# Will this change to a Trainium2 kernel pass its check?

The kernel runs 4 model parts in a row (aimv2, gmlpb, mamba370, rnnt) on the 8 cores of one Trainium2 chip. It is written with Tile and Bass and kept as a source tree under src/, which a build step joins into one file. The check builds it, runs it in the instruction-level simulator with the race detector on, and compares the outputs with a reference. The source before the change passes.

## The change

~~~diff
--- a/src/aimv2/gates.py
+++ b/src/aimv2/gates.py
@@ -8,7 +8,7 @@
     nc = k.nc
     with section(k, "aimv2_gates"):
         k.stream.take(nc.vector)
-        groups = Groups(k, Ring([(k.bank[b], k.bank[b + 1]) for b in (0, 4, 2)]))
+        groups = Groups(k, Ring([(k.bank[b], k.bank[b + 1]) for b in (0, 6, 2)]))
         def behind(g):
             if g == 0:
                 weights.halves(k)
--- a/src/aimv2/own.py
+++ b/src/aimv2/own.py
@@ -29,7 +29,8 @@
         groups = Groups(k, Ring([(k.bank[4], k.bank[5])]))
         last[0].hold(nc.tensor, last[1])
         made = groups.sums(LAST[0], k["h2T_d"][:])
-        finished(k, "h2T_a", *own.turn((k.bank[7], k.bank[6])))
+        turned = own.turn((k.bank[7], k.bank[6]))
+        finished(k, ["h2T_a", "bank6", "bank7"], *turned)
         nc.scalar.preload_act_table_set(SILU)
         finished(k, "hida_d", (k.dve, groups.out(made, D, k["hida_d"])))
         finished(k, "brow", (k.io[0], rows))
--- a/src/aimv2/project.py
+++ b/src/aimv2/project.py
@@ -21,7 +21,9 @@
             last = nc.tensor.matmul(k.bank[n][0:ABC, :], k["recv1a"][:, h, :], k[f"wo{h // 4}"][:, h % 4, cols], start=h == 0, stop=h == 7)
         c = k.pe(last)
         k.pe.hold(nc.vector, c)
-        k.dve.hold(nc.scalar, k.dve(nc.vector.tensor_tensor(k["x1_0"][:, cols], k.bank[n][0:ABC, :], k["xo_0"][:, cols], ALU.add)))
+        added = k.dve(nc.vector.tensor_tensor(k["x1_0"][:, cols], k.bank[n][0:ABC, :], k["xo_0"][:, cols], ALU.add))
+        finished(k, f"bank{n}", (k.dve, added))
+        k.dve.hold(nc.scalar, added)
         k.act(nc.scalar.activation(k["h2_0"][:, cols], k["x1_0"][:, cols], ACT.Square, scale=1 / 32, accum_out=st[0:ABC, n:n + 1]))
         if n:
             for j in range(2):
--- a/src/schedule.py
+++ b/src/schedule.py
@@ -38,7 +38,8 @@
     dense_out(k)
     exchange.send(k, (k["recv4"][:], k["send4"][:], "R p q l -> S p R q l"))
     arrived = k.nc.gpsimd.tensor_copy(k["ghalf"][0:1, 0:1], k["recv4"][0:1, 0, 0, 0:1])
-    exchange.to_other(k, (k["hidr_d"][:], k["hidp_d"][:]))
+    with k.tc.issue_after(arrived.ins):
+        exchange.to_other(k, (k["hidr_d"][:], k["hidp_d"][:]))
     early = outputs.gather_early(k, arrived)
     sequence(k)
     exchange.send(k, *[(k[f"recv5_{f}"][:], k[f"send5_{f}"][:], "R p S l -> S p R l") for f in range(2)])
~~~

## Review

The change moves a bank pair in gates.py, adds finished records in own.py and project.py, and wraps a send in schedule.py. What does src/schedule.py order around these stages?

~~~text
$ cat -n src/schedule.py | sed -n '1,80p'
1	from src.aimv2 import loads as aimv2_loads
2	from src.aimv2.attention import attention
3	from src.aimv2.dense import dense
4	from src.aimv2.gates import gates
5	from src.aimv2.own import own_tokens
6	from src.common import exchange, outputs
7	from src.gmlpb import loads as gmlpb_loads
8	from src.gmlpb.config import RUN
9	from src.gmlpb.dense_out import dense_out
10	from src.gmlpb.spatial import spatial
11	from src.mamba370 import loads as mamba_loads
12	from src.mamba370.sequence import sequence
13	from src.rnnt.last import last
14	from src.rnnt import loads as rnnt_loads
15	LOADS = [*gmlpb_loads.POSITION, *aimv2_loads.FIRST, *mamba_loads.W_IN[:2], aimv2_loads.DOWN[0][0], *gmlpb_loads.W_IN[:2], *aimv2_loads.DOWN[0][1:],
16	         mamba_loads.W_IN[2], gmlpb_loads.W_IN[2], *gmlpb_loads.W_OUT, aimv2_loads.DOWN[1][0], mamba_loads.W_OUT[2], *aimv2_loads.DOWN[1][1:],
17	         *mamba_loads.W_OUT[:2], *rnnt_loads.GATES[2:], *rnnt_loads.GATES[:2], *rnnt_loads.DENSE]
18	SLOT = [*range(10),
19	        10, 11,
20	        13, 0, 1, 2, 3,
21	        12, 10, 11, 14,
22	        4, 0, 5, 6,
23	        8, 9,
24	        1, 10, 11, 14,
25	        0, 12, 9, 8, 7]
26	def run(k):
27	    attention(k)
28	    turn = "R e S t -> S e R t"
29	    exchange.send(k, (k["recv1a"][:], k["send1a"][:], turn), (k["recv1b"][:], k["send1b"][:], turn))
30	    own_tokens(k)
31	    exchange.to_other(k, *[(k[f"h2P_{s}"][:], k[f"h2T_{s}"][:]) for s in "da"])
32	    gates(k)
33	    exchange.to_other(k, (k["hidr_a"][:], k["hidp_a"][:]))
34	    dense(k)
35	    exchange.send(k, (k["recv2"][:], k["gvn"][:].rearrange("p (s f) -> p s f", s=8), f"R (t q) S f -> S (R t) q f;t={RUN}"))
36	    spatial(k)
37	    exchange.send(k, *[(k[f"recv3_{q}"][:], k[f"send3_{q}"][:], "R f S t -> S f R t") for q in range(2)])
38	    dense_out(k)
39	    exchange.send(k, (k["recv4"][:], k["send4"][:], "R p q l -> S p R q l"))
40	    arrived = k.nc.gpsimd.tensor_copy(k["ghalf"][0:1, 0:1], k["recv4"][0:1, 0, 0, 0:1])
41	    exchange.to_other(k, (k["hidr_d"][:], k["hidp_d"][:]))
42	    early = outputs.gather_early(k, arrived)
43	    sequence(k)
44	    exchange.send(k, *[(k[f"recv5_{f}"][:], k[f"send5_{f}"][:], "R p S l -> S p R l") for f in range(2)])
45	    arrived = k.nc.gpsimd.tensor_copy(k["ghalf"][0:1, 1:2], k["recv5_1"][0:1, 0, 0:1])
46	    with k.tc.issue_after(arrived.ins):
47	        exchange.send(k, *[(k[f"recvb_{i}"][:], k[f"sendb_{i}"][:], "R p S q l -> S p R q l") for i in range(2)])
48	    outputs.store_early(k, *early)
49	    last(k)
50	    outputs.late(k, arrived)
~~~

schedule.py shows attention, own_tokens, gates, dense, and, further down, the hidr_d send at line 41, traced after the gpsimd copy of line 40. How does gates.py use the bank pairs in its ring and what follows in behind?

~~~text
$ cat -n src/aimv2/gates.py | sed -n '1,60p'
1	from src.aimv2.gate_up import FIRST, Groups
2	from src.common import vectors
3	from src.common.dims import ABC, ACT, LN_EXP
4	from src.common.lanes import Ring
5	from src.common.section import behind as ending, finished, section
6	from src.mamba370 import weights
7	def gates(k):
8	    nc = k.nc
9	    with section(k, "aimv2_gates"):
10	        k.stream.take(nc.vector)
11	        groups = Groups(k, Ring([(k.bank[b], k.bank[b + 1]) for b in (0, 4, 2)]))
12	        def behind(g):
13	            if g == 0:
14	                weights.halves(k)
15	            if 1 <= g <= 3:
16	                weights.fold(k, g - 1)
17	            if g == 3:
18	                k.stream.issue("wout1")
19	        own, other = ("h2T_a", "hida_a"), ("h2P_a", "hidp_a")
20	        for g, ((src, out), tiles) in enumerate(((own, FIRST[0]), *((other, tiles) for tiles in FIRST), *((own, tiles) for tiles in FIRST[1:]))):
21	            finished(k, out, (k.dve, groups.out(groups.sums(tiles, k[src][:]), ABC, k[out])))
22	            behind(g)
23	        nc.scalar.preload_act_table_set(LN_EXP)
24	        k.act(nc.scalar.activation(k["hf"][:], k["spread"][:, vectors.A_LOG], ACT.Exp))
25	        weights.tap_diagonals(k)
26	        ending(k)
~~~

The schedule has own_tokens at line 30, a to_other send at line 31 and gates at line 32. Which banks, finished records and waits does src/aimv2/own.py hold?

~~~text
$ cat -n src/aimv2/own.py | sed -n '1,70p'
1	from src.aimv2.gate_up import LAST, Groups
2	from src.aimv2.project import Own
3	from src.common.dims import D, SILU
4	from src.common.lanes import Ring, Steps
5	from src.common.section import behind, finished, section
6	from src.gmlpb import offset
7	from src.gmlpb.loads import constants
8	def own_tokens(k):
9	    nc = k.nc
10	    with section(k, "aimv2_own"):
11	        own = Own(k)
12	        sums = Steps(k)
13	        for h in (1, 0):
14	            for c in range(4):
15	                offset.row_sum(k, sums, 4 * h + c)
16	            k.stream.release(f"wp{h}", *sums.at[f"WS{4 * h + 3}"])
17	        offset.diagonal(k, sums)
18	        k.stream.issue("win2")
19	        rows = constants(k, k.io[0])
20	        own.last_sums()
21	        own.sums(0)
22	        own.last_root()
23	        c = own.sums(1)
24	        finished(k, ["recv1a", "recv1b"], (k.pe, c))
25	        k.stream.issue("down02")
26	        last = own.last_turn(k.bank[6])
27	        finished(k, "h2T_d", last)
28	        own.root()
29	        groups = Groups(k, Ring([(k.bank[4], k.bank[5])]))
30	        last[0].hold(nc.tensor, last[1])
31	        made = groups.sums(LAST[0], k["h2T_d"][:])
32	        finished(k, "h2T_a", *own.turn((k.bank[7], k.bank[6])))
33	        nc.scalar.preload_act_table_set(SILU)
34	        finished(k, "hida_d", (k.dve, groups.out(made, D, k["hida_d"])))
35	        finished(k, "brow", (k.io[0], rows))
36	        behind(k)
~~~

The change records bank{n} in a method of project.py. Which banks does src/aimv2/project.py write and read, and what is n there?

~~~text
$ cat -n src/aimv2/project.py | sed -n '1,60p'
1	from src.common.dims import ABC, ACT, ALU, D
2	from src.common.pe import flip
3	from src.common.norms import rstd
4	from src.common.section import finished
5	from src.common.vectors import column
6	class Own:
7	    def __init__(self, k):
8	        self.k = k
9	    def last_sums(self):
10	        k, nc, st = self.k, self.k.nc, self.k["stats2"]
11	        for h in range(8):
12	            k.stream.ready(nc.tensor, f"wo{h // 4}")
13	            for n in range(2):
14	                last = nc.tensor.matmul(k.bank[2][D * n:D * n + D, :], k["recv1b"][:, h, :], k[f"wo{h // 4}"][:, h % 4, 512 * n:512 * n + 512], start=h == 0, stop=h == 7)
15	        k.pe.hold(nc.vector, k.pe(last))
16	        k.dve.hold(nc.scalar, k.dve(nc.vector.tensor_tensor(k["x1_1"][:], k.bank[2][:], k["xo_1"][:], ALU.add)))
17	        self.squared = k.act(nc.scalar.activation(k["h2_1"][:], k["x1_1"][:], ACT.Square, scale=1 / 32, accum_out=st[:, 4:5]))
18	    def sums(self, n):
19	        k, nc, st, cols = self.k, self.k.nc, self.k["stats2"], slice(512 * n, 512 * n + 512)
20	        for h in range(8):
21	            last = nc.tensor.matmul(k.bank[n][0:ABC, :], k["recv1a"][:, h, :], k[f"wo{h // 4}"][:, h % 4, cols], start=h == 0, stop=h == 7)
22	        c = k.pe(last)
23	        k.pe.hold(nc.vector, c)
24	        k.dve.hold(nc.scalar, k.dve(nc.vector.tensor_tensor(k["x1_0"][:, cols], k.bank[n][0:ABC, :], k["xo_0"][:, cols], ALU.add)))
25	        k.act(nc.scalar.activation(k["h2_0"][:, cols], k["x1_0"][:, cols], ACT.Square, scale=1 / 32, accum_out=st[0:ABC, n:n + 1]))
26	        if n:
27	            for j in range(2):
28	                k.stream.release(f"wo{j}", k.pe, c)
29	        return c
30	    def last_root(self):
31	        k, nc, st = self.k, self.k.nc, self.k["stats2"]
32	        k.act.hold(nc.tensor, self.squared)
33	        c = k.pe(nc.tensor.matmul(k.bank[3][:, 0:1], k["fold"][:], st[:, 4:5], start=True, stop=True))
34	        k.act.hold(nc.vector, rstd(k, st[:, 5:6], k.bank[3][:, 0:1], [(k.pe, c)]))
35	        self.last_scaled = k.dve(nc.vector.tensor_scalar(k["h2_1"][:], k["x1_1"][:], st[:, 5:6], None, ALU.mult))
36	    def last_turn(self, bank):
37	        k, nc = self.k, self.k.nc
38	        k.dve.hold(nc.tensor, self.last_scaled)
39	        view, c = flip(k, bank, k["h2_1"][:], 128, 4)
40	        k.pe.hold(nc.vector, c)
41	        gain = column(k, "aimv2_g_m", 8)
42	        for n in range(2):
43	            tiles = slice(4 * n, 4 * n + 4)
44	            last = nc.vector.tensor_tensor(k["h2T_d"][:, tiles], view[:, :, D * n:D * n + D], gain[:, tiles].unsqueeze(2).to_broadcast([128, 4, D]), ALU.mult)
45	        return k.dve, k.dve(last)
46	    def root(self):
47	        k, nc, dve, st = self.k, self.k.nc, self.k.dve, self.k["stats2"]
48	        k.act.hold(nc.vector)
49	        total = dve(nc.vector.tensor_tensor(st[0:ABC, 2:3], st[0:ABC, 0:1], st[0:ABC, 1:2], ALU.add))
50	        k.act.hold(nc.vector, rstd(k, st[0:ABC, 3:4], st[0:ABC, 2:3], [(dve, total)]))
51	        self.scaled = []
52	        for n in range(2):
53	            cols = slice(512 * n, 512 * n + 512)
54	            self.scaled.append(dve(nc.vector.tensor_scalar(k["h2_0"][:, cols], k["x1_0"][:, cols], st[0:ABC, 3:4], None, ALU.mult)))
55	        finished(k, ["xo_0", "xo_1"], (dve, dve.n))
56	    def turn(self, banks):
57	        k, nc, out, gain = self.k, self.k.nc, [], column(self.k, "aimv2_g_m", 8)
58	        for n, (engine, lane) in enumerate(((nc.scalar, k.act), (nc.vector, k.dve))):
59	            k.dve.hold(nc.tensor, self.scaled[n])
60	            view, c = flip(k, banks[n], k["h2_0"][:, 512 * n:512 * n + 512], ABC, 4)
~~~

Hazards named: bank6 and bank7 of own.turn reused early in gates; bank4 and bank5 left for longer; bank0 and bank1 records; the hidr_d send possibly blocked by, or ordered after, the copy of line 40. What do section and finished do with a name and its recorded ends?

~~~text
$ cat -n src/common/section.py | sed -n '1,60p'
1	from contextlib import contextmanager
2	@contextmanager
3	def section(k, name):
4	    for lane in k.lanes:
5	        lane.restart()
6	    k.stream.restart()
7	    k.used, k.early, done = {}, {}, {}
8	    with k.tc.tile_critical(name=name, done=done):
9	        yield
10	        ends = [(lane, lane.n) for lane in k.lanes if lane.n and lane not in k.loose]
11	        for tensor_name, tensor in k.used.items():
12	            for lane, count in k.early.get(tensor_name, ends):
13	                done.setdefault((lane.sem, count), []).append(tensor[:])
14	        for lane in k.lanes:
15	            if lane.n:
16	                done.setdefault((lane.sem, lane.n), [])
17	    k.used = None
18	def finished(k, names, *at):
19	    last = {}
20	    for lane, count in at:
21	        last[lane] = max(count, last.get(lane, 0))
22	    at = tuple(last.items())
23	    for n in [names] if isinstance(names, str) else names:
24	        k.early[n] = at
25	def behind(k):
26	    t = k["scrap"]
27	    k.dve(k.nc.vector.memset(t[0:1, 0:1], 0.0))
28	    k.act(k.nc.scalar.copy(t[32:33, 0:1], k["eps"][32:33, :]))
29	    if k.pool.n:
30	        k.pool.hold(k.nc.gpsimd)
31	        k.pool(k.nc.gpsimd.memset(t[64:65, 0:1], 0.0))
~~~

section.py lines 10 to 13 release a tensor at its finished entry alone when one exists, otherwise at the ends of the non-loose lanes. So an incomplete list can leave a race, unless another wait covers it. What does the rest of Own.turn return for bank7 and bank6?

~~~text
$ cat -n src/aimv2/project.py | sed -n '56,80p'
56	    def turn(self, banks):
57	        k, nc, out, gain = self.k, self.k.nc, [], column(self.k, "aimv2_g_m", 8)
58	        for n, (engine, lane) in enumerate(((nc.scalar, k.act), (nc.vector, k.dve))):
59	            k.dve.hold(nc.tensor, self.scaled[n])
60	            view, c = flip(k, banks[n], k["h2_0"][:, 512 * n:512 * n + 512], ABC, 4)
61	            k.pe.hold(engine, c)
62	            if engine is nc.vector:
63	                last = engine.tensor_tensor(k["h2T_a"][:, 4:8], view, gain[:, 4:8].unsqueeze(2).to_broadcast([128, 4, ABC]), ALU.mult)
64	            else:
65	                for t in range(4):
66	                    last = engine.activation(k["h2T_a"][:, t], view[:, t], ACT.Copy, scale=gain[:, t:t + 1])
67	            out.append((lane, lane(last)))
68	        return out
~~~

own.py uses bank0, bank1, bank2, bank3, bank6, bank7, bank4 and bank5, and Own.turn ends on act for bank7 and on dve for bank6; both ends are in the record. The fourth part wraps exchange.to_other. What instructions, queues and engines do send and to_other use in src/common/exchange.py?

~~~text
$ cat -n src/common/exchange.py | sed -n '1,60p'
1	from concourse import mybir
2	from concourse.replica_groups import get_cc_xor_peer_info
3	CORES = [list(range(8))]
4	ENGINES = 4 * 16 + 4 * 8
5	def send(k, *moves):
6	    with k.tc.collective(replica_groups=CORES, shared_outs=[m[0] for m in moves], sems=len(moves)) as cc:
7	        for sem, (out, src, pattern) in zip(cc.sems, moves):
8	            pattern, *sizes = pattern.split(";")
9	            how = "rearrange" if "S" in pattern.split("->")[0] else "repeat"
10	            sizes = {name: int(n) for name, n in (s.split("=") for s in sizes)}
11	            count = cc.remote_dma_broadcast_einops(out, src, remote_sem=sem, sizes=sizes or None, **{how: pattern})
12	            cc.wait_inc(sem, count, acquire=[out])
13	def to_first(k, *sets):
14	    with k.tc.collective(replica_groups=CORES, shared_outs=[s[0] for s in sets], sems=len(sets), stream="outputs", alternate_barrier_sems=True) as cc:
15	        for arm in k.tc.SwitchCoreId([mybir.EngineType.Pool], n=128):
16	            rank = arm.logical % 8
17	            peer = get_cc_xor_peer_info(arm.logical, rank, node_id_4=arm.node_id_4)
18	            for sem, (buffer, parts) in zip(cc.sems, sets):
19	                for place, src in parts:
20	                    cc.remote_dma(place(rank), src, remote_sem=sem, pid=peer.peer_pid, routing_id=peer.peer_routing_id, dma_engine_mask=peer.peer_dma_mask)
21	                if rank == 0:
22	                    cc.wait_inc(sem, len(parts) * ENGINES, acquire=[buffer])
23	def to_other(k, *moves):
24	    with k.tc.collective(replica_groups=CORES, shared_outs=[m[0] for m in moves], sems=len(moves), stream="pairs", alternate_barrier_sems=True) as cc:
25	        for arm in k.tc.SwitchCoreId([mybir.EngineType.Pool], n=128):
26	            peer = get_cc_xor_peer_info(arm.logical, 1, node_id_4=arm.node_id_4)
27	            for sem, (out, src) in zip(cc.sems, moves):
28	                cc.remote_dma(out, src, remote_sem=sem, pid=peer.peer_pid, routing_id=peer.peer_routing_id, dma_engine_mask=peer.peer_dma_mask)
29	                cc.wait_inc(sem, peer.peer_dma_mask.bit_count(), acquire=[out])
~~~

to_other uses k.tc.SwitchCoreId (exchange.py line 25), send does not. What do gather_early in src/common/outputs.py and its bodies contain, and do they include to_first with its switch?

~~~text
$ cat -n src/common/outputs.py | sed -n '1,60p'
1	from src.common import exchange
2	from src.common.dims import A, AB, ABC, B, BF16, C, CORES, D, SEQ
3	def _tokens(t, n):
4	    a = lambda g: lambda rank: g[0:480, :].rearrange("(i c j) f -> c i j f", c=CORES, j=SEQ)[rank]
5	    b = lambda g: lambda rank: g[480 + B * rank:480 + B * rank + B, :]
6	    c = lambda g: lambda rank: g[512 + C * rank:512 + C * rank + C, :]
7	    return [(a, t[0:A, :]), (b, t[A:AB, :])] + ([(c, t[AB:ABC, :])] if n == ABC else [])
8	def _last(t):
9	    part = lambda n: lambda g: lambda rank: g[D * rank:D * rank + D, 512 * n:512 * n + 512]
10	    return [(part(n), t[D * n:D * n + D, :]) for n in range(2)]
11	def _halves(t):
12	    part = lambda j: lambda g: lambda rank: g.rearrange("(i c s) f -> c i s f", c=CORES, s=SEQ)[rank][:, :, 256 * j:256 * j + 256]
13	    return [(part(j), t[64 * j:64 * j + A]) for j in range(2)]
14	def gather(k, *sets):
15	    out = [k.nc.dram_tensor(name, [rows, cols], BF16) for name, rows, cols, _ in sets]
16	    exchange.to_first(k, *[(g[:], [(place(g[:]), src) for place, src in parts]) for g, (*_, parts) in zip(out, sets)])
17	    return out
18	def store(k, out, g, cols=512, by=16):
19	    with k.tc.If(k.core == 0):
20	        for c in range(0, g.shape[1], cols) if by else [None]:
21	            to, fro = out, g
22	            if by:
23	                to, fro = (t[:, c:c + cols].rearrange("(a b) f -> b a f", b=by) for t in (to, fro))
24	            k.nc.sync.dma_start(out=to, in_=fro)
25	def gather_early(k, after):
26	    with k.tc.issue_after(after.ins):
27	        return gather(k, ("y1_all", 768, 512, _tokens(k["y1"], ABC)))
28	def store_early(k, y1):
29	    mark = k.nc.dram_tensor("mark", [1, 16], BF16)
30	    with k.tc.issue_after(k.nc.sync.dma_start(out=mark[:, :], in_=k["sendb_0"][0:1, 0, 0, 0:16]).ins):
31	        store(k, k.outs[1], y1[:])
32	def late(k, after):
33	    with k.tc.issue_after(after.ins):
34	        y0, y2, rest, y3 = gather(k, ("y0_all", 768, 1024, _tokens(k["y0_0"], ABC)), ("y2_all", 512, 1024, _tokens(k["y2"], AB)), ("y0_rest", 512, 1024, _last(k["y0_1"])), ("y3_all", 480, 512, _halves(k["y3"])))
35	    store(k, k.outs[0][0:768, :], y0[:])
36	    store(k, k.outs[2], y2[:])
37	    store(k, k.outs[0][768:1280, :], rest[:])
38	    store(k, k.outs[3], y3[:], by=None)
~~~

The gathers in outputs.py lines 26 and 33 wrap to_first with the same SwitchCoreId on Pool inside issue_after, so the block form itself is already in use in the passing source. gates hands its banks to later sections. Which banks does src/aimv2/dense.py touch, and what does it record as finished?

~~~text
$ cat -n src/aimv2/dense.py | sed -n '1,60p'
1	from src.aimv2 import gate_up
2	from src.aimv2.down import first_out, first_sums
3	from src.common.dims import GELU, LN_EXP
4	from src.common.section import behind as ending, finished, section
5	from src.gmlpb import dense_in, offset
6	EARLY = 2
7	def dense(k):
8	    nc = k.nc
9	    with section(k, "aimv2_dense"):
10	        pieces = [(k.bank[6], slice(0, 384)), (k.bank[4], slice(384, 512))]
11	        counts = [first_sums(k, 0, bank, cols=cols) for bank, cols in pieces]
12	        seconds = [k.bank[b] for b in (5, 7, 0)]
13	        dense_in.open_second(k, seconds)
14	        places = [k.bank[b] for b in (1, 2, 3, 6)]
15	        counts += [offset.product(k, i, places[i]) for i in range(3)]
16	        ready = dense_in.norm_in(k, [(lambda i=i, p=p: first_out(k, 0, *p, counts[i]), p[1]) for i, p in enumerate(pieces)], k.bank[4])
17	        nc.scalar.preload_act_table_set(GELU)
18	        k.dve.hold(nc.tensor, ready - 4)
19	        counts.append(offset.product(k, 3, places[3]))
20	        engines = ((nc.scalar, k.act), (nc.vector, k.dve))
21	        added = [offset.product_out(k, i, places[i], counts[2 + i], *engines[i % 2]) for i in range(4)]
22	        finished(k, "goff", *added[2:])
23	        done = dense_in.second_half(k, ready, seconds)
24	        nc.scalar.preload_act_table_set(LN_EXP)
25	        c = dense_in.norm_second(k, done)
26	        ready = dense_in.rstd_second(k, c)
27	        send = dense_in.scale_second(k, ready)
28	        finished(k, "gvn", (k.dve, send))
29	        nc.scalar.preload_act_table_set(GELU)
30	        banks = [k.bank[b] for b in (3, 1, 2)]
31	        for lane, c in added:
32	            lane.hold(nc.tensor, c)
33	        counts = dense_in.first_half(k, banks)
34	        pairs = (k.bank[6], k.bank[4]), seconds[0:2]
35	        sums = gate_up.later(k, 0, pairs[0])
36	        k.pe.hold(nc.sync, sums[1])
37	        k.stream.issue("down10")
38	        gelued = list(dense_in.gelu_first(k, counts, banks))
39	        k.act.hold(nc.tensor, done[1])
40	        gate_up.later(k, 1, pairs[1], 0, EARLY)
41	        end = gate_up.later_out(k, 0, pairs[0], sums)
42	        for b, c in zip((0, 3, 1, 2), [done[2], *gelued]):
43	            finished(k, f"bank{b}", (k.act, c))
44	        finished(k, ["bank4", "bank6", "hidp_d"], (k.dve, end))
45	        ending(k)
~~~

dense.py uses banks 6, 4, 5, 7, 0, 1, 2, 3; gates leaves its banks with default ends, and own leaves bank2 and bank3 with default ends, so gates still has to wait for the ends of the non-loose lanes of own. Where is hidr_d consumed or its memory shared, through hid and the placements?

~~~text
$ grep -rnE 'hid\(|hidr|hida_|"hid|f"hid|\{kind\}|RECV|^[A-Z_]+ = .*[0-9]{4}' src
src/aimv2/gates.py:19:        own, other = ("h2T_a", "hida_a"), ("h2P_a", "hidp_a")
src/aimv2/down.py:10:        last = nc.tensor.matmul(bank[0:ABC, cols], hid(k, f, "a"), k[f"down{n}{f // 8}"][:, f % 8, cols], start=f == lo, stop=f == hi - 1)
src/aimv2/down.py:32:            last = nc.tensor.matmul(bank[D * n:D * n + D, :], hid(k, f, "d"), k[f"down{n}{f // 8}"][:, f % 8, :], start=f == lo, stop=f == hi - 1)
src/aimv2/config.py:4:CHUNKS = {"0a": (0, 256), "0b": (256, 256), "1": (512, 512), "2": (1024, 256)}
src/aimv2/config.py:5:BLOCKS = [(0, 512), (512, 512), (1024, 256)]
src/aimv2/plan.py:2:from src.common.arena import CONST, EXTRA, RECV
src/aimv2/plan.py:23:    "send1a": (RECV + 14848, [128, 8, ABC], BF16),
src/aimv2/plan.py:29:    "recv1a": (RECV, [128, 8, ABC], BF16),
src/aimv2/plan.py:30:    "recv1b": (RECV + 1536, [128, 8, D], BF16),
src/aimv2/plan.py:40:    **{f"{n}_{s}": (base, [128, HALF, w], BF16) for n, at in (("hida", (W + 32768, W + 34880)), ("hidr", (W + 36288, W + 38400)), ("hidp", (RECV, RECV + 14848)))
src/aimv2/dense.py:44:        finished(k, ["bank4", "bank6", "hidp_d"], (k.dve, end))
src/aimv2/own.py:34:        finished(k, "hida_d", (k.dve, groups.out(made, D, k["hida_d"])))
src/aimv2/loads.py:20:FIRST = [(f"wo{j}", [128, 4, 1024], _cols("aimv2_w_o", 0, 1024, 512 * j, 512 * j + 512)) for j in range(2)]
src/aimv2/gate_up.py:5:LATER = [(LAST[0], "h2P_d", "hidp_d"), (LAST[1], "h2P_d", "hidp_d"), (LAST[1], "h2T_d", "hida_d")]
src/aimv2/gate_up.py:6:def hid(k, f, kind):
src/aimv2/gate_up.py:7:    return k[f"hida_{kind}"][:, f, :] if f < HALF else k[f"hidr_{kind}"][:, f - HALF, :]
src/schedule.py:33:    exchange.to_other(k, (k["hidr_a"][:], k["hidp_a"][:]))
src/schedule.py:41:    exchange.to_other(k, (k["hidr_d"][:], k["hidp_d"][:]))
src/common/arena.py:3:KB = 1024
src/common/arena.py:6:RECV = 6 * KB
src/common/vectors.py:2:from src.common.arena import CONST, RECV
src/common/vectors.py:14:    "brows": (RECV + 10240, [65, 202], BF16),
src/common/vectors.py:15:    "blhs": (RECV + 10752, [65, 128], BF16),
src/common/vectors.py:17:    "prow": (RECV + 8704, [128, 768], BF16),
src/gmlpb/plan.py:1:from src.common.arena import CONST, EXTRA, RECV, RING, SLOT
src/gmlpb/plan.py:5:WPP = [*(RING + 13 * SLOT + 1536 * i for i in range(4)), *(EXTRA + 1536 * i for i in range(4))]
src/gmlpb/plan.py:23:    "recv2": (RECV + 2560, [128, RUNS, OURS], BF16),
src/gmlpb/plan.py:24:    "recv3_0": (RECV + 5632, [128, CORES, ABC], BF16),
src/gmlpb/plan.py:25:    "recv3_1": (RECV + 7168, [128, CORES, ABC], BF16),
src/gmlpb/dense_out.py:39:        finished(k, "hida_d", (dve, multiplied))
src/gmlpb/loads.py:24:W_IN = [(f"win{j}", [128, 4, 1024], _w_in(j)) for j in (1, 2, 0)]
src/gmlpb/spatial.py:30:        finished(k, "hidp_d", (k.dve, gate_up.later_out(k, 1, pair, sums)))
src/mamba370/plan.py:1:from src.common.arena import CONST, EXTRA, RECV
src/mamba370/plan.py:12:    "recv4": (RECV + 8704, [128, CORES, 4, AB], BF16),
src/mamba370/plan.py:37:    "recv5_0": (RECV + 12800, [128, CORES, AB], BF16),
src/mamba370/plan.py:38:    "recv5_1": (RECV + 13824, [128, CORES, AB], BF16),
src/mamba370/plan.py:41:    "recvb_0": (RECV, [128, CORES, 2, AB], BF16),
src/mamba370/plan.py:42:    "recvb_1": (RECV + 2048, [128, CORES, 2, AB], BF16),
~~~

The src grep for RECV listed every placement there: above RECV + 14848 it shows send1a and hidp_d, and recv5_1 begins at RECV + 13824. What are the area bases and D, and do other plans place tiles around W + 38400 to W + 39808?

~~~text
$ grep -rnE '^(KB|CONST|RECV|EXTRA|WORK|RING|SLOT|HALF|D|A|AB|ABC|B|C|A, .*) ?=|W \+ 3[2-9][0-9]{3}|W \+ 4[01][0-9]{3}' src
src/aimv2/plan.py:12:    "garows": (W + 34400, [128, 8], BF16),
src/aimv2/plan.py:13:    "ga": (W + 34400 + 256, [128, 8], F32),
src/aimv2/plan.py:14:    "stats1": (W + 34688, [128, 2, 16], F32),
src/aimv2/plan.py:15:    "junk": (W + 34816, [128, DIM], BF16),
src/aimv2/plan.py:17:    **{f"xn{i}": (W + 36864 + 2048 * i, [128, DIM], BF16) for i in range(XN)},
src/aimv2/plan.py:19:    **{f"p{i}": (W + 36864 + 2560 * i, [128, T], BF16) for i in range(NP)},
src/aimv2/plan.py:40:    **{f"{n}_{s}": (base, [128, HALF, w], BF16) for n, at in (("hida", (W + 32768, W + 34880)), ("hidr", (W + 36288, W + 38400)), ("hidp", (RECV, RECV + 14848)))
src/aimv2/plan.py:44:    "sg0": (W + 39808, [128, 480], BF16),
src/aimv2/plan.py:45:    "sg1": (W + 40768, [128, 480], BF16),
src/aimv2/plan.py:46:    "x1p": (W + 39808, [ABC, 512], F32),
src/aimv2/plan.py:48:    "dpart": (W + 39808, [128, 6, D], F32),
src/schedule.py:18:SLOT = [*range(10),
src/common/arena.py:3:KB = 1024
src/common/arena.py:5:CONST = 0
src/common/arena.py:6:RECV = 6 * KB
src/common/arena.py:7:WORK = 22 * KB
src/common/arena.py:8:RING = 86 * KB
src/common/arena.py:9:SLOT = 8 * KB
src/common/arena.py:11:EXTRA = RING + SLOT * SLOTS
src/common/dims.py:7:A, B, C, D = 60, 4, 32, 64
src/mamba370/plan.py:6:    "dtap": (W + 41856, [128, 16, 128], BF16),
~~~

The grep gave RECV = 6 KB, WORK = 22 KB and D = 64. A stricter order on the hidr_d send is weighed as open but likely harmless.

## Verdict

1. The change moves the second gates pair from banks 4, 5 to 6, 7, releases banks 0, 1, 6, 7 of own earlier, and queues the hidr_d send behind the copy of recv4.
2. Banks 0, 1: project.py line 21 writes with PE and line 24 reads on DVE after a PE hold. The new record is that DVE count, so it covers both; own.py shows no later use.
3. Banks 6, 7: Own.turn reads bank7 on ACT and bank6 on DVE (lines 58 to 67). Both ends are recorded for both banks. The earlier DVE read of bank6 in last_turn has a lower DVE count.
4. Banks 4, 5: gates no longer touches them. dense.py lines 10 and 12 do; own releases them at its full ends through section.py line 12. Banks 6, 7 leave gates at the full ends of gates, and dense waits for these.
5. Send: outputs.py lines 26 and 33 already wrap a Pool SwitchCoreId in issue_after. recv4 does not depend on hidr_d, which is traced later, so a cycle is unlikely.
6. The later read of hidp_d weighs most. It starts at RECV + 14848; recv5_1 ends there, and the other placement above is the early send1a. The alternating barrier rule and the rnnt readers were not read: open, likely harmless.

Forecast: passes.

## The check

~~~text
tile_stack_aimv2_gmlpb_mamba370_rnnt.py: 53 modules, 2313 lines
Relative error of output 0 in the simulator: 3.605e-03
Relative error of output 1 in the simulator: 5.556e-03
Relative error of output 2 in the simulator: 7.394e-03
Relative error of output 3 in the simulator: 8.626e-03
1 passed
~~~

## What the pass rests on

The check passed, so the four changes hold as patched, though the pass does not say by which line. In gates.py line 11 each turn of the Ring keeps its own credit, which Ring.take in lanes.py lines 21 to 27 waits on. Does the kernel still pass if the third turn takes the same two banks as the second?

The ring in gates.py guards banks by turn index, not by bank. With pairs at 0, 6 and 2, three groups lie in separate banks, and the fourth group waits for the reads of the first. If the third turn also takes banks 6 and 7, its credit is still None, so PE starts group 2 there without a wait for ACT and DVE, which read group 1 (gate_up.py lines 39 and 43). The race detector should report a RaceCondition on bank6 or bank7 between a matmul and such a read.

~~~diff
--- a/src/aimv2/gates.py
+++ b/src/aimv2/gates.py
@@ -8,7 +8,7 @@
     nc = k.nc
     with section(k, "aimv2_gates"):
         k.stream.take(nc.vector)
-        groups = Groups(k, Ring([(k.bank[b], k.bank[b + 1]) for b in (0, 6, 2)]))
+        groups = Groups(k, Ring([(k.bank[b], k.bank[b + 1]) for b in (0, 6, 6)]))
         def behind(g):
             if g == 0:
                 weights.halves(k)
~~~

Data race: the detector stops the run with a RaceCondition on bank6 or bank7, between a PE matmul of the third gates group and the ACT or DVE read of the second.

~~~text
tile_stack_aimv2_gmlpb_mamba370_rnnt.py: 53 modules, 2313 lines
E   concourse.bass_interp.WorkerRaceCondition: Worker process crashed during simulation: 6 (exit code 1), 8 (exit code 1)
E   Worker 6 raised bass_rust.PsumBankConflict: PSUM bank conflict (core 5): Activation READ(bank6) and the earlier PE WRITE(bank6) both use PSUM bank 6, partitions 0-31, and nothing orders them: the earlier instruction is PE instruction #791 and engine Activation is only synchronized with PE instructions through #782. Two engines may not access one 2048-byte PSUM bank within the same 32-partition quadrant at the same time, reads included and whether or not their bytes overlap (here partitions 0-127 on PE and 0-127 on Activation): the bank is one single-ported RAM per partition and the hardware does not arbitrate. On trn2 the NEFF runs to completion and NRT reports TRAINIUM_NC_ERROR_TYPE_PSUM_COLLISION (NRT_EXEC_COMPLETED_WITH_ERR, code 1004), a colliding read can return corrupted data and a colliding Activation or DVE write is mostly dropped; measured for every pairing of a PE write, an Activation read or write and a DVE read or write in one block, clean across quadrants and across banks. Order the two with a semaphore wait, or put them on different banks. (neuron-cc's scheduler fen
E   Prior Instruction I-2319 :  PE Matmult out=[dt.float32@bank6_set:[[512, 128], [1, 96]]] in=[dt.bfloat16@timed_kernel/h2P_a_1644_set:[[768, 128], [1, 96]], dt.bfloat16@timed_kernel/gate1_158_set:[[4096, 128], [1, 128]]] start_tensor_calc=True stop_tensor_calc=False tile_size=(128, 128) tile_position=(0, 0)  layer=timed_kernel
E   Current Instruction I-2306 : ACT Activation wait:S[pe]>=118 out=[dt.bfloat16@timed_kernel/sg1_2304_set:[[480, 128], [1, 384]]] in=[dt.float32@bank6_set:[[512, 128], [1, 384]], 0, 1, 0] func=ActivationFunctionType.Silu  update:S[act]++1 layer=timed_kernel
E   Prior WRITE AP: PhysicalAccessPattern(ap=[[512, 128], [1, 96]], offset=0, dtype=dt.float32, dynamic_ap_info=None, memref='bank6', memsetref='bank6_set', shape_register=None, bass_ap=None)
E   Current READ AP: PhysicalAccessPattern(ap=[[512, 128], [1, 384]], offset=0, dtype=dt.float32, dynamic_ap_info=None, memref='bank6', memsetref='bank6_set', shape_register=None, bass_ap=None)
E   Prior Instruction Traceback:
E     File "test_sim_stack_aimv2_gmlpb_mamba370_rnnt.py", line 1161, in test_tile_stack_aimv2_gmlpb_mamba370_rnnt
E       _rtest()
E     File "test_sim_stack_aimv2_gmlpb_mamba370_rnnt.py", line 867, in test_tile_stack_aimv2_gmlpb_mamba370_rnnt
E       _ret = tile_stack_aimv2_gmlpb_mamba370_rnnt_kernel(tc, ins, outs)
E     File "src/main.py:28, in tile_stack_aimv2_gmlpb_mamba370_rnnt_kernel
E       schedule__run(k)
E     File "src/schedule.py:32, in schedule__run
E       aimv2_gates__gates(k)
E     File "src/aimv2/gates.py:21, in aimv2_gates__gates
E       common_section__finished(k, out, (k.dve, groups.out(groups.sums(tiles, k[src][:]), common_dims__ABC, k[out])))
E     File "src/aimv2/gate_up.py:32, in sums
E       return tiles, pair, aimv2_gate_up___sums(self.k, pair, tiles, src)
E     File "src/aimv2/gate_up.py:20, in aimv2_gate_up___sums
E       last = k.nc.tensor.matmul(pair[which][:, at:at + n], w[:, kt, :], src[:, kt, :], start=kt == 0, stop=kt == 7)
E   Current Instruction Traceback:
E     File "test_sim_stack_aimv2_gmlpb_mamba370_rnnt.py", line 1161, in test_tile_stack_aimv2_gmlpb_mamba370_rnnt
E       _rtest()
E     File "test_sim_stack_aimv2_gmlpb_mamba370_rnnt.py", line 867, in test_tile_stack_aimv2_gmlpb_mamba370_rnnt
E       _ret = tile_stack_aimv2_gmlpb_mamba370_rnnt_kernel(tc, ins, outs)
E     File "src/main.py:28, in tile_stack_aimv2_gmlpb_mamba370_rnnt_kernel
E       schedule__run(k)
E     File "src/schedule.py:32, in schedule__run
E       aimv2_gates__gates(k)
E     File "src/aimv2/gates.py:21, in aimv2_gates__gates
E       common_section__finished(k, out, (k.dve, groups.out(groups.sums(tiles, k[src][:]), common_dims__ABC, k[out])))
E     File "src/aimv2/gate_up.py:39, in out
E       c = k.act(nc.scalar.activation(sg, pair[0][:, 0:n * cnt], common_dims__ACT.Silu))
E   (The other workers' errors are in this exception's `raised`, and on stderr.)
1 failed
~~~

## Why

In src/aimv2/gates.py the ring gives three turns three separate bank pairs, and each turn keeps its own credit. With the third turn also on banks 6 and 7, that turn had no credit to wait on when the third group began. Worker 6 then raised PsumBankConflict on bank6: nothing ordered a PE matmul of the third group, on h2P_a and gate1, against the ACT Silu read of the second group, into sg1. The runs do not isolate the new finished records in own.py and project.py or the queued hidr_d send; these passed together with the moved pair.

In these runs the gates ring held with three disjoint bank pairs, starting at 0, 6, 2, and failed when its second and third turns shared one pair.

Read before the verdict: src/schedule.py:1-80, src/aimv2/gates.py:1-60, src/aimv2/own.py:1-70, src/aimv2/project.py:1-60, src/common/section.py:1-60, src/aimv2/project.py:56-80, src/common/exchange.py:1-60, src/common/outputs.py:1-60, src/aimv2/dense.py:1-60.
